# Will this change to a Trainium2 kernel pass its check?

The kernel runs 3 model parts in a row (dcn, ernie, nllbd) on the 8 cores of one Trainium2 chip. It is written with Tile and Bass and kept as a source tree under src/, which a build step joins into one file. The check builds it, runs it in the instruction-level simulator with the race detector on, and compares the outputs with a reference. The source before the change passes.

## The change

~~~diff
--- a/src/nllbd/memory.py
+++ b/src/nllbd/memory.py
@@ -4,12 +4,13 @@
 BF16 = mybir.dt.bfloat16
 def run(k, turned, banks):
     nc, n, t = k.nc, k.stream.get("nllbd.mem"), k.new("nllbd.mem.t")
-    for i in range(c.KT):
-        pt = k.arena.bank(turned[i % 2], (128, c.MEM_TILES, 128), BF16, name="turn")
-        for j in range(c.MEM_TILES):
-            nc.tensor.transpose(pt[:, j, :], n[:, j, i :: c.KT], k.ident[:])
-        (nc.scalar.copy if i % 2 else nc.vector.tensor_copy)(t[:, i, :], pt[:].rearrange("p t n -> p (t n)"))
-        if i == c.KT - 1:
+    for i in range(0, c.KT, 2):
+        pt = k.arena.bank(turned[i // 2 % 2], (128, 2, c.MEM_TILES, 128), BF16, name="turn")
+        for b in range(2):
+            for j in range(c.MEM_TILES):
+                nc.tensor.transpose(pt[:, b, j, :], n[:, j, i + b :: c.KT], k.ident[:])
+        nc.scalar.copy(t[:, i : i + 2, :], pt[:].rearrange("p b t n -> p b (t n)"))
+        if i == c.KT - 2:
             k.stream.release("nllbd.mem")
         yield
     proj.heads(k, proj.small(k, "ck"), t, "b_ck", k.new("nllbd.ck")[:], banks[0])
--- a/src/schedule.py
+++ b/src/schedule.py
@@ -69,6 +69,8 @@
         qkv.own(k)
         dcn_out.send(k, [0, 1, 2])
         qkv.peer(k)
+        k.nllbd_vec.cast(5)
+        nllbd_tables.mask(k)
         steps(k.memory, 1)
         work = other_work(k, late)
         fill = lambda gap: [work[step]() for step in FILL.get(gap, ())]
@@ -97,11 +99,10 @@
             next(work, None)
 def first_layer(k, me, other):
     nc = k.nc
-    warm.spin(k, 7, 36)
+    warm.spin(k, 7, 24)
     load.turn(k, 0)
     load.turn(k, 1)
-    k.dcn_vec.cast(6)
-    both(cross.Layer(k, 0, [0, 1]))
+    both(cross.Layer(k, 0, [0, 1]), lambda: k.dcn_vec.cast(6))
     d1 = deep.First(k, [2, 3, 4, 5])
     d1.part(0)
     d1.part(1)
@@ -130,20 +131,18 @@
         second.relu(bank, h2, "d2")
     norm.variance(k, 3)
     deep.share(k, "d3", h2, [6, 7])
+    norm.finish(k)
     third = deep.Own(k, "d3", h2, [0, 1, 2, 3], 1, "d3", "n")
     for m in range(dcn_config.KT):
         third.product(m)
-    k.nllbd_vec.cast(5)
-    nllbd_tables.mask(k)
-    k.memory = memory.run(k, [4, 5], [2, 3])
-    steps(k.memory, 8)
-    norm.finish(k)
     for m in range(dcn_config.KT):
         third.close(m)
-    warm.spin(k, 7, 30)
     norm.output(k, third.acc)
-def both(layer):
+    k.memory = memory.run(k, [6, 7], [2, 3])
+    steps(k.memory, 4)
+def both(layer, between=lambda: None):
     layer.part(0)
+    between()
     layer.part(1)
     layer.finish()
 def other_work(k, part):
~~~

## Review

The diff moves memory.run to banks 6 and 7, moves casts, shortens one warm spin and removes another, and reorders norm.finish. What does src/schedule.py show of the order of the steps around the first layer?

~~~text
$ cat -n src/schedule.py | sed -n '1,80p'
1	from contextlib import ExitStack
2	from concourse import mybir
3	from src.common import consts, norms, warm
4	from src.common.arena import Arena
5	from src.common.exchange import Exchange
6	from src.common.kernel import Kernel
7	from src.common.pipeline import Pipes
8	from src.common.spmd import Core
9	from src.common.stream import CALM, SLOT, SLOW, Stream
10	from src.dcn import config as dcn_config
11	from src.dcn import cross, deep, load, norm
12	from src.dcn import out as dcn_out
13	from src.dcn import plan as dcn_plan
14	from src.ernie import attention, mlp, oproj, qkv
15	from src.ernie import config as ernie_config
16	from src.ernie import out as ernie_out
17	from src.ernie import plan as ernie_plan
18	from src.ernie import tables as ernie_tables
19	from src.nllbd import config as nllbd_config
20	from src.nllbd import inputs, layer, memory
21	from src.nllbd import plan as nllbd_plan
22	from src.nllbd import tables as nllbd_tables
23	BF16 = mybir.dt.bfloat16
24	ET = mybir.EngineType
25	STAGES = [
26	    *("dcn.load", "dcn.c0", "dcn.d1", "dcn.c1", "dcn.d2", "dcn.d3", "ernie.qkv"),
27	    *("early.attn", "early.mlp", "nllbd.mem", "nllbd.run", "late.attn", "late.mlp"),
28	]
29	BESIDE = {
30	    "late.attn": {"early.attn", "early.mlp", "nllbd.mem", "nllbd.run"},
31	    "late.mlp": {"early.mlp", "nllbd.mem", "nllbd.run"},
32	}
33	RING = 27
34	def buffers():
35	    ring = [("ring", (128, RING * SLOT // 2), BF16, STAGES[0], STAGES[-1])]
36	    fixed = [(n, s, d, STAGES[0], STAGES[-1]) for n, s, d in consts.BUFFERS]
37	    return ring + fixed + dcn_plan.BUFFERS + ernie_plan.BUFFERS + nllbd_plan.BUFFERS
38	def shards():
39	    return dcn_config.shards() | ernie_config.shards() | nllbd_config.shards()
40	def run(tc, ins, outs):
41	    nc = tc.nc
42	    k = Kernel(tc, ins, outs)
43	    with ExitStack() as stack:
44	        k.arena = Arena(tc, STAGES, buffers(), BESIDE)
45	        k.arena.open(stack)
46	        k.y0 = nc.dram_tensor("y0_rank0", [1024, 1024], BF16)
47	        k.y1 = nc.dram_tensor("y1_rank0", [768, 1024], BF16)
48	        landing = dcn_plan.SHARED + ernie_plan.SHARED + nllbd_plan.SHARED
49	        for name in landing:
50	            k.new(name)
51	        shared = [k[n][:] for n in landing] + [k.y0[:, :], k.y1[:, :]]
52	        me, other = Core(nc.sync), Core(nc.scalar)
53	        x = load.tiles(k)
54	        load.fetch(k, x, 0, me, nc.sync)
55	        load.fetch(k, x, 1, other, nc.scalar)
56	        load.vectors(k, nc.scalar)
57	        k.pipes = Pipes(tc)
58	        k.stream = Stream(tc, k.arena.sbuf_pool, k.arena.where["ring"], RING, nc.sync)
59	        dcn = dcn_plan.loads(ins, me)
60	        k.stream.follow(dcn)
61	        consts.build(k)
62	        k.exchange = stack.enter_context(Exchange(tc, sems=26, shared=shared))
63	        norms.load_tables(k)
64	        stages(k, me, other)
65	def stages(k, me, other):
66	    with k.tc.manual_schedule(engines={ET.PE, ET.Activation, ET.DVE, ET.Pool, ET.SP}):
67	        first_layer(k, me, other)
68	        early, late = ernie_config.EARLY, ernie_config.LATE
69	        qkv.own(k)
70	        dcn_out.send(k, [0, 1, 2])
71	        qkv.peer(k)
72	        steps(k.memory, 1)
73	        work = other_work(k, late)
74	        fill = lambda gap: [work[step]() for step in FILL.get(gap, ())]
75	        front(k, early, fill)
76	        layer.run(k, [4, 5, 6, 7], fill, lambda: stored_early(k), lambda: stored_late(k, fill))
77	        k.exchange.finish()
78	FILL = {
79	    "mo": ["attend"] * 2,
80	    "x1": ["attend"] * 2,
~~~

The lines show that steps(k.memory, 1) follows qkv.peer, and that manual_schedule covers all five engines, so program order may be kept. Stage names and BESIDE of src/schedule.py are known, while placement is not. What does src/common/arena.py show of how banks and buffers are placed and guarded?

~~~text
$ cat -n src/common/arena.py | sed -n '1,80p'
1	from concourse import bass, mybir
2	LIMIT = 207 * 1024
3	BANKS = 8
4	BANK_BYTES = 2048
5	def _size(shape, dtype):
6	    n = mybir.dt.size(dtype)
7	    for d in shape[1:]:
8	        n *= d
9	    return -(-n // 64) * 64
10	class Arena:
11	    def __init__(self, tc, stages, buffers, beside):
12	        self.tc, self.where, self.specs, self.when = tc, {}, {}, {}
13	        place = {name: i for i, name in enumerate(stages)}
14	        for name, shape, dtype, first, last in buffers:
15	            assert name not in self.specs, name
16	            self.specs[name] = (shape, dtype)
17	            used = set(stages[place[first] : place[last] + 1])
18	            self.when[name] = used, used.union(*(beside.get(s, ()) for s in used))
19	        self._place()
20	    def _meet(self, a, b):
21	        (a, near_a), (b, near_b) = self.when[a], self.when[b]
22	        return bool(a & near_b or b & near_a)
23	    def _place(self):
24	        size = {n: _size(*spec) for n, spec in self.specs.items()}
25	        for name in sorted(size, key=lambda n: (-size[n], n)):
26	            at = 0
27	            for lo, hi in sorted((self.where[o], self.where[o] + size[o]) for o in self.where if self._meet(o, name)):
28	                if at + size[name] <= lo:
29	                    break
30	                at = max(at, hi)
31	            self.where[name] = at
32	        self.top = max(self.where[n] + size[n] for n in size)
33	        assert self.top <= LIMIT, f"SBUF plan needs {self.top} bytes per partition: {sorted((-s, n) for n, s in size.items())[:50]}"
34	    def open(self, stack):
35	        self.sbuf_pool = stack.enter_context(self.tc.tile_pool(name="arena", bufs=1))
36	        self.psum_pool = stack.enter_context(self.tc.tile_pool(name="banks", bufs=1, space=bass.MemoryType.PSUM))
37	    def sb(self, name):
38	        shape, dtype = self.specs[name]
39	        return self.sbuf_pool.tile(list(shape), dtype, name=name.replace(".", "_"), offset=self.where[name])
40	    def bank(self, index, shape, dtype=mybir.dt.float32, name="acc"):
41	        assert _size(shape, dtype) <= BANK_BYTES and index < BANKS, (index, shape)
42	        return self.psum_pool.tile(list(shape), dtype, name=name, offset=index * BANK_BYTES)
~~~

Three arena facts matter: bank size is 2048 bytes, the placement is by stage names, and tiles sit at fixed offsets. Hazards: bank size overflow, stage overlap of nllbd.mem.t and tables. What values of KT and MEM_TILES does src/nllbd/config.py set?

~~~text
$ cat -n src/nllbd/config.py | sed -n '1,60p'
1	POS = 96
2	PART = POS // 2
3	KT = 8
4	DIM = 64
5	HEADS = 2
6	OWN = HEADS * DIM
7	MEM = 384
8	MEM_TILES = MEM // 128
9	HIDDEN = 512
10	SCALE = 0.125
11	EPS = 1e-5
12	NEG = -(2.0**30)
13	ALL = ("core_a", "core_b", "hbm")
14	def shards():
15	    cols = (None, ALL)
16	    out = {f"nllbd_w_{n}": cols for n in ("q", "k", "v", "o", "cq", "ck", "cv", "co", "up")}
17	    out["nllbd_w_down"] = (ALL, None)
18	    out |= {f"nllbd_b_{n}": (ALL,) for n in ("q", "k", "v", "o", "cq", "ck", "cv", "co", "up", "down")}
19	    return out
~~~

Arena lines placed buffers by first and last stage but gave no spans. Which stages do the nllbd buffers carry in src/nllbd/plan.py?

~~~text
$ cat -n src/nllbd/plan.py | sed -n '1,80p'
1	from concourse import mybir
2	from src.common.stream import Load, packed
3	from src.nllbd import config as c
4	F32, BF16 = mybir.dt.float32, mybir.dt.bfloat16
5	ALL = (128, c.KT, c.POS)
6	WIDE = (c.POS, 1024)
7	NORMS = ("g_a", "b_a", "g_c", "b_c", "g_m", "b_m")
8	OWN = ("b_q", "b_k", "b_cq", "b_ck", "b_up")
9	BIAS_ROWS = ("b_v", "b_cv", "b_o", "b_co", "b_down")
10	ROWS = 8 * len(NORMS) + 4 + 8
11	SMALL = {"memory": ("ck", "cv"), "small": ("q", "k", "v", "o", "cq", "co")}
12	MEM, RUN = "dcn.d3", "nllbd.run"
13	BUFFERS = [
14	    ("nllbd.vec.raw", (6, 1664), BF16, "dcn.load", MEM),
15	    ("nllbd.vec.cols", (128, ROWS), F32, "dcn.load", RUN),
16	    ("nllbd.rows", (1, len(BIAS_ROWS), 128), BF16, "dcn.load", RUN),
17	    ("nllbd.tq", (c.POS, 1), F32, "dcn.load", MEM),
18	    ("nllbd.tk", (c.POS, c.POS), F32, "dcn.load", MEM),
19	    ("nllbd.mask", (c.POS, c.POS), BF16, "dcn.load", RUN),
20	    ("nllbd.mem.t", (128, c.KT, c.MEM), BF16, MEM, "ernie.qkv"),
21	    ("nllbd.ck", (128, c.MEM), BF16, MEM, RUN),
22	    ("nllbd.cv", (128, c.MEM_TILES, c.OWN), BF16, MEM, RUN),
23	    ("nllbd.take", WIDE, BF16, "dcn.load", RUN),
24	    ("nllbd.x1", WIDE, F32, RUN, RUN),
25	    ("nllbd.x2", WIDE, F32, RUN, RUN),
26	    ("nllbd.xn", WIDE, BF16, RUN, RUN),
27	    ("nllbd.bn", (c.POS, 2, 6), F32, RUN, RUN),
28	    ("nllbd.mv", (c.POS, 3), F32, RUN, RUN),
29	    ("nllbd.h", ALL, BF16, RUN, RUN),
30	    ("nllbd.qk", (128, 2, c.POS), BF16, RUN, RUN),
31	    ("nllbd.v", (c.POS, 1, c.OWN), BF16, RUN, RUN),
32	    ("nllbd.p", (c.POS, 2, c.MEM), BF16, RUN, RUN),
33	    ("nllbd.pt", (128, 2, c.MEM_TILES, c.POS), BF16, RUN, RUN),
34	    ("nllbd.tops", (c.POS, 4), F32, RUN, RUN),
35	    ("nllbd.work", (128, c.POS), F32, RUN, RUN),
36	    ("nllbd.mix", (128, 2, c.POS), BF16, RUN, RUN),
37	    ("nllbd.y", (c.POS, 3, c.OWN), BF16, RUN, RUN),
38	    ("nllbd.hid", (128, 4, c.POS), BF16, RUN, RUN),
39	    ("nllbd.part", (c.POS, 8, c.OWN), BF16, RUN, RUN),
40	    ("nllbd.out", WIDE, BF16, RUN, RUN),
41	]
42	LANDING = [
43	    *((f"nllbd.m{i}", ALL, BF16, "dcn.load", RUN) for i in range(2)),
44	    *((f"nllbd.y{i}", (c.POS, 8, c.OWN), BF16, "dcn.load", RUN) for i in range(3)),
45	    ("nllbd.parts", (c.POS, 8, c.OWN), BF16, "dcn.load", RUN),
46	]
47	BUFFERS += LANDING
48	SHARED = ["nllbd.take", *(name for name, *_ in LANDING)]
49	def loads(ins, core):
50	    w = {n: ins["nllbd_w_" + n] for names in (*SMALL.values(), ("up", "down")) for n in names}
51	    rows = {n: packed(a, c.KT) for n, a in w.items()}
52	    for n in ("o", "co"):
53	        rows[n] = w[n].rearrange("(k p) n -> p k n", p=128)
54	    rows["down"] = packed(w["down"], 4)
55	    def several(load):
56	        parts = [(lambda t, i=i: t[:, i], rows[n]) for i, n in enumerate(SMALL[load])]
57	        return Load("nllbd." + load, (len(parts), 8, 128), parts)
58	    up = Load("nllbd.up", (8, c.HIDDEN), [(lambda t: t[:], rows["up"])])
59	    down = Load("nllbd.down", (4, 1024), [(lambda t: t[:], rows["down"])])
60	    mem = ins["nllbd_mem"].rearrange("(t p) f -> p t f", p=128)
61	    return [Load("nllbd.mem", (c.MEM_TILES, 1024), [(lambda t: t[:], mem)]), several("memory"), several("small"), up, down]
~~~

MEM_TILES 3 gives bank use 2*3*128*2 = 1536 bytes, below 2048. plan.py ends nllbd.vec.raw, tq and tk at dcn.d3, while the change uses them after qkv.peer. What does src/nllbd/tables.py do with them?

~~~text
$ cat -n src/nllbd/tables.py | sed -n '1,50p'
1	import numpy as np
2	from concourse import mybir
3	from src.common.stream import fetch as fetch_group
4	from src.common.vectors import Vectors
5	from src.nllbd import config as c
6	from src.nllbd import plan
7	ALU = mybir.AluOpType
8	def vectors(k, engine):
9	    items = [(n, [k.ins["nllbd_" + n]], {"b_up": 4}.get(n, 8 if n in plan.NORMS else 1)) for n in plan.NORMS + plan.OWN]
10	    k.nllbd_vec = Vectors(k, "nllbd.vec", items, engine)
11	def fetch(k, engine):
12	    rows, tq = k.new("nllbd.rows"), k.new("nllbd.tq")
13	    moves = [(rows[:, i, :], k.ins["nllbd_" + n].rearrange("(o n) -> o n", o=1)) for i, n in enumerate(plan.BIAS_ROWS)]
14	    places = 2 * np.arange(c.PART)[None, :] + np.arange(2)[:, None]
15	    table = k.nc.inline_tensor(places.astype(np.float32).reshape(c.POS, 1))
16	    moves.append((tq[:], table[:, :]))
17	    fetch_group(k.tc, engine, k.tc.alloc_semaphore("nllbd_tables"), moves, [rows, tq])
18	def mask(k):
19	    for bias in ("b_q", "b_cq"):
20	        col = k.nllbd_vec.col(bias)
21	        k.nc.vector.tensor_scalar(col, col, c.SCALE, None, op0=ALU.mult)
22	    tk, m = k.new("nllbd.tk"), k.new("nllbd.mask")
23	    k.nc.gpsimd.iota(tk[:], pattern=[[1, 2], [2, c.PART]], base=0, channel_multiplier=0, allow_small_or_imprecise_dtypes=True)
24	    k.nc.vector.tensor_scalar(m[:], tk[:], k["nllbd.tq"][:], c.NEG, op0=ALU.is_gt, op1=ALU.mult)
~~~

tables.py imports Vectors from src/common/vectors.py and makes k.nllbd_vec with it. Which tiles, engines and banks does cast in src/common/vectors.py use?

~~~text
$ cat -n src/common/vectors.py | sed -n '1,60p'
1	from concourse import mybir
2	from src.common.stream import fetch
3	class Vectors:
4	    def __init__(self, k, name, items, engine):
5	        self.k, self.at, self.groups, moves = k, {}, [], []
6	        self.raw, self.tile = k.new(name + ".raw"), k.new(name + ".cols")
7	        self.short = k.new(name + ".short") if name + ".short" in k.arena.specs else None
8	        for key, views, m in items:
9	            if not self.groups or self.groups[-1][0] != m:
10	                self.groups.append([m, 0])
11	            g = len(self.groups) - 1
12	            self.at[key] = g, self.groups[g][1]
13	            for v in views:
14	                row = self.groups[g][1]
15	                moves.append((self.rows(g)[row : row + 1], v.rearrange("(o n) -> o n", o=1)))
16	                self.groups[g][1] += 1
17	        self.first = [0]
18	        for m, rows in self.groups:
19	            self.first.append(self.first[-1] + m * even(rows))
20	        fetch(k.tc, engine, k.tc.alloc_semaphore(name.replace(".", "_")), moves, [self.raw])
21	    def rows(self, g):
22	        at = 128 * sum(m for m, _ in self.groups[:g])
23	        return self.raw[:, at : at + 128 * self.groups[g][0]]
24	    def cast(self, bank):
25	        nc, n = self.k.nc, self.first[-1]
26	        pt = self.k.arena.bank(bank, (128, n), mybir.dt.bfloat16, name="turn")
27	        for g, (m, rows) in enumerate(self.groups):
28	            for b in range(m):
29	                at = self.first[g] + b * even(rows)
30	                nc.tensor.transpose(pt[:, at : at + rows], self.rows(g)[:rows, b::m], self.k.ident[:rows, :rows])
31	        for g, (m, rows) in enumerate(self.groups):
32	            blocks = slice(self.first[g], self.first[g + 1])
33	            tiles = [t[:, blocks].rearrange("p (m r) -> p m r", m=m)[:, :, :rows] for t in (pt, self.tile, self.short) if t]
34	            for out in tiles[1:]:
35	                nc.vector.tensor_copy(out, tiles[0])
36	    def place(self, key, index):
37	        g, row = self.at[key]
38	        view, b = divmod(index, self.groups[g][0])
39	        return self.first[g] + b * even(self.groups[g][1]) + row + view
40	    def col(self, key, index=0):
41	        i = self.place(key, index)
42	        return self.tile[:, i : i + 1]
43	    def row(self, key, index, n):
44	        at, step = self.place(key, index), even(self.groups[self.at[key][0]][1])
45	        return self.short[:, at : at + step * (n - 1) + 1 : step]
46	    def seed(self, accs, *keys):
47	        nc, ident = self.k.nc, self.k.ident
48	        for m in range(accs.blocks):
49	            for i, key in enumerate(keys):
50	                g, row = self.at[key]
51	                step, n = self.groups[g]
52	                pick = ident[:n, row : row + 1].broadcast_to([n, accs.used])
53	                start = i == 0 and accs.opens_bank(m)
54	                nc.tensor.matmul(accs(m), lhsT=self.rows(g)[:n, m::step], rhs=pick, start=start, stop=False)
55	def even(n):
56	    return n + n % 2
~~~

The nllbd stage spans are known. Which ernie buffers begin at ernie.qkv or live there, so that they may share bytes with nllbd.vec.raw, tq or tk?

~~~text
$ cat -n src/ernie/plan.py | sed -n '1,80p'
1	from concourse import mybir
2	from src.common.stream import Load, halves, packed
3	from src.common.spmd import span
4	from src.ernie import config as c
5	F32, BF16 = mybir.dt.float32, mybir.dt.bfloat16
6	BOTH = (128, 2 * c.KT, c.TOK)
7	QKV, ATTN = "ernie.qkv", "late.attn"
8	BUFFERS = [
9	    ("ernie.vec.raw", (4, 512), BF16, "dcn.load", "dcn.d3"),
10	    ("ernie.vec.cols", (128, 16), F32, "dcn.load", "late.mlp"),
11	    ("ernie.vec.short", (128, 16), BF16, "dcn.load", "late.mlp"),
12	    ("ernie.tab.n", (c.TILE, 4, c.DIM // 2), BF16, "dcn.load", "dcn.d3"),
13	    ("ernie.tab.d", (c.TILE, 4, c.DIM), BF16, "dcn.load", "dcn.d3"),
14	    ("ernie.tab", (128, 2, c.TOK), BF16, "dcn.load", QKV),
15	    ("ernie.tabr", (128, 2, c.TOK), F32, QKV, QKV),
16	    ("ernie.turn", (128, 128), BF16, "dcn.load", QKV),
17	    ("ernie.tq", (128, 2), F32, "dcn.load", "dcn.d3"),
18	    ("ernie.tk", (128, 4, c.KEYS), F32, "dcn.load", "dcn.d3"),
19	    ("ernie.mask", (128, 2, 4, c.KEYS), BF16, "dcn.load", ATTN),
20	    ("ernie.sq", BOTH, BF16, QKV, QKV),
21	    ("ernie.r", (128, c.TOK), F32, QKV, QKV),
22	    ("ernie.rs", (128, c.TOK), F32, QKV, QKV),
23	    ("ernie.gx", BOTH, BF16, QKV, QKV),
24	    ("ernie.k", (128, 1, c.TOK), BF16, QKV, "late.mlp"),
25	    ("ernie.vr", (128, c.TOK), BF16, QKV, QKV),
26	    ("ernie.vo", (c.KEYS, c.KEY_TILES, c.DIM), BF16, QKV, "late.mlp"),
27	    ("ernie.qs", (128, 2, 2, c.TOK), BF16, QKV, QKV),
28	    ("ernie.rope", (128, 2, 2, 2, c.TOK), BF16, QKV, QKV),
29	    ("ernie.keys", (128, 4, c.TOK), BF16, "dcn.load", ATTN),
30	    ("ernie.v", (128, c.KEY_TILES, c.DIM), BF16, "dcn.load", ATTN),
31	    ("ernie.q", (128, c.UNITS, c.HEADS, c.ROWS), BF16, QKV, ATTN),
32	    ("ernie.tops", (128, c.UNITS, 2), F32, QKV, ATTN),
33	]
34	SHARED = ["ernie.keys", "ernie.v"]
35	def part_buffers(part):
36	    n, tiles, name = part.n, part.units[0] // 2 + 1, part.name
37	    block = (128, c.KT, n)
38	    attn, rest = name + ".attn", name + ".mlp"
39	    own = [
40	        ("p", (128, 3, tiles, 128), BF16, attn, attn),
41	        ("pt", (128, 2, tiles, 128), BF16, attn, attn),
42	        ("work", (128, 128), F32, attn, attn),
43	        ("mo", (128, c.HEADS, n), BF16, attn, rest),
44	        ("x1", block, F32, rest, rest),
45	        ("x1o", block, BF16, rest, rest),
46	        ("gx", (128, 2 * c.KT, 2, n), BF16, rest, rest),
47	        ("sq", (128, 2 * c.KT, 2, n), BF16, rest, rest),
48	        ("r", (128, 2 * n), F32, rest, rest),
49	        ("act", (128, 2, 2, part.group, 2 * n), BF16, rest, rest),
50	        ("hid", (128, c.MT, 2 * n), BF16, rest, rest),
51	        ("part", (128, 2, 2, c.KT, n), BF16, rest, rest),
52	        ("yo", block, BF16, rest, rest),
53	        *((f"out{i}", (rows, c.HALF), BF16, rest, rest) for i, rows in enumerate(part.tiles)),
54	    ]
55	    landing = [("mp", (128, c.HEADS, n), BF16), ("x1p", (128, 3, c.KT, n), BF16), ("pp", (128, 4, c.KT, n), BF16)]
56	    own += [(s, shape, d, "dcn.load", rest) for s, shape, d in landing]
57	    return [(f"{name}.{s}", *spec) for s, *spec in own]
58	BUFFERS += part_buffers(c.EARLY) + part_buffers(c.LATE)
59	SHARED += [f"{p.name}.{s}" for p in (c.EARLY, c.LATE) for s in ("mp", "x1p", "pp")]
60	def loads(ins, core):
61	    w = {n: ins[f"ernie_w_{n}"] for n in ("q", "k", "v", "o", "gate", "up", "down")}
62	    own_first = list(enumerate(core.halves(c.HALF)))
63	    def rows(n, start):
64	        return packed(w[n][span(start, c.HALF), :], c.KT)
65	    kv = [(lambda t, h=h, i=i: t[:, h, i], rows(n, start)) for h, start in own_first for i, n in enumerate(("k", "v"))]
66	    out = [Load("ernie.kv", (2, 2, c.KT, c.DIM), kv), *halves("ernie.q", core, w["q"], c.HALF)]
67	    heads = [
68	        (lambda t, h=h: t[:, h * c.HEADS : (h + 1) * c.HEADS], w["o"][span(start, 1024), :].rearrange("(k p) n -> p k n", p=128))
69	        for h, start in enumerate(core.halves(1024))
70	    ]
71	    out.append(Load("ernie.o", (2 * c.HEADS, c.HALF), heads))
72	    for n in ("gate", "up"):
73	        parts = [(lambda t, h=h: t[:, h * c.KT : (h + 1) * c.KT], rows(n, start)) for h, start in own_first]
74	        out.append(Load("ernie." + n, (2 * c.KT, c.HIDDEN), parts))
75	    return out + [Load("ernie.down", (c.MT, 1024), [(lambda t: t[:], packed(w["down"], c.MT))])]
~~~

The schedule shows qkv.own and qkv.peer standing before the moved cast. Which tiles do they create, and which banks do they use in src/ernie/qkv.py?

~~~text
$ cat -n src/ernie/qkv.py | sed -n '1,80p'
1	from concourse import mybir
2	from src.common import norms
3	from src.common.matmul import Accumulators, blocked, project
4	from src.ernie import config as c
5	F32, BF16 = mybir.dt.float32, mybir.dt.bfloat16
6	ALU = mybir.AluOpType
7	KV, STAT, Q, ROT = 4, 5, (6, 7, 0, 1), (2, 3)
8	def own(k):
9	    k.new("ernie.gx"), k.new("ernie.sq")
10	    _scaled(k, 0, k["dcn.yo"][:, :, 64:])
11	    k.kv_acc = Accumulators(k, [KV], c.TOK, 2)
12	    _kv(k, 0)
13	def _scaled(k, half, x):
14	    gx, sq = (k[n][:, half * c.KT : (half + 1) * c.KT, :] for n in ("ernie.gx", "ernie.sq"))
15	    norms.gain_and_square(k, x, gx, sq, k.ernie_vec.row("g_a", half * c.KT, c.KT), busy=half == 1)
16	def _kv(k, half):
17	    w = k.stream.get("ernie.kv")[:, half].rearrange("p m k c -> p k m c")
18	    project(k, k.kv_acc, range(2), [(w, 0, k["ernie.gx"][:, half * c.KT :], c.KT)], first=half == 0, last=half == 1)
19	def _query(k, g):
20	    acc = Accumulators(k, [Q[g]], c.TOK, 2)
21	    w = [blocked(t[:]) for t in k.stream.both("ernie.q")]
22	    project(k, acc, range(2), [(w[h], 0, k["ernie.gx"][:, h * c.KT :], c.KT) for h in range(2)], column=2 * g)
23	    return acc.tiles[0][:]
24	def peer(k):
25	    nc = k.nc
26	    _scaled(k, 1, k["dcn.yp"][:])
27	    _kv(k, 1)
28	    r, tab = k.new("ernie.r"), k.new("ernie.tabr")
29	    ps = norms.column_sums(k, STAT, [k["ernie.sq"][:]], c.TOK)
30	    rs = k.new("ernie.rs")
31	    norms.rstd(k, r[:], ps[:], c.EPS, scale=1.0 / (2 * c.HALF), more=[(rs[:], k.root[:])])
32	    ahead = _query(k, 0)
33	    v = values(k, r)
34	    nc.vector.tensor_tensor(tab[:], k["ernie.tab"][:], norms.over(rs[:], 2), op=ALU.mult)
35	    own, copies, tmp = k.new("ernie.k"), k.new("ernie.qs"), k.new("ernie.rope")
36	    rope(k, own[:], k.kv_acc.tiles[0][:, 0:1, :], copies[:, 1, 0:1], tmp[:, 1, :, 0:1], ROT[1])
37	    k.stream.release("ernie.kv")
38	    keys, all_v = k["ernie.keys"], k["ernie.v"]
39	    k.exchange.gather_half(
40	        (lambda pair: keys[:, pair], own[:, 0]), (lambda pair: all_v[pair * c.KEYS : (pair + 1) * c.KEYS], v[:])
41	    )
42	    q = k.new("ernie.q")
43	    for g in range(4):
44	        raw, ahead = ahead, _query(k, g + 1) if g < 3 else None
45	        out = q[:, :, 2 * g : 2 * g + 2, :].rearrange("p s h n -> p h s n")
46	        rope(k, out, raw, copies[:, g % 2], tmp[:, g % 2], ROT[g % 2])
47	    k.stream.release("ernie.q.0", "ernie.q.1")
48	def values(k, r):
49	    raw, v = k.new("ernie.vr"), k.new("ernie.vo")
50	    k.nc.vector.tensor_tensor(raw[:], k.kv_acc(1), r[:], op=ALU.mult)
51	    pt = k.arena.bank(STAT, (c.KEYS, c.KEY_TILES, c.DIM), BF16, name="turn")
52	    for t in range(c.KEY_TILES):
53	        k.nc.tensor.transpose(pt[:, t, :], raw[:, t * c.KEYS : (t + 1) * c.KEYS], k.ident[:])
54	    k.nc.scalar.copy(v[:], pt[:])
55	    return v
56	def rope(k, out, raw, copy, tmp, bank):
57	    nc, tab, n = k.nc, k["ernie.tabr"], raw.shape[1]
58	    cos, sin = (norms.over(tab[:, i, :], n) for i in range(2))
59	    nc.scalar.copy(copy, raw)
60	    rot = k.arena.bank(bank, (128, n, c.TOK), F32, name="rot")
61	    for i in range(n):
62	        nc.tensor.matmul(rot[:, i, :], lhsT=k["ernie.turn"][:], rhs=copy[:, i, :], start=i == 0, stop=i == n - 1)
63	    a, b = tmp[:, 0], tmp[:, 1]
64	    nc.vector.tensor_tensor(a, raw, cos, op=ALU.mult)
65	    nc.vector.tensor_tensor(b, rot[:], sin, op=ALU.mult)
66	    if len(out.shape) == 4:
67	        a, b = (x.rearrange("p h (s n) -> p h s n", n=c.ROWS) for x in (a, b))
68	    nc.vector.tensor_tensor(out, a, b, op=ALU.add)
~~~

The lines show that Vectors.cast reads nllbd.vec.raw and mask reads nllbd.tq and writes nllbd.tk, all planned only until dcn.d3, while qkv.peer creates ernie.qkv tiles first. What do the docs say of tiles placed at an explicit offset and their overlaps?

~~~text
$ grep -rnE 'offset=|overlap|manual_schedule|bad read|deadlock' docs
(library or docs, not printed)
~~~

Placement depends on sizes in bytes, and the plan lines leave open the sizes that Arena._place sorts on. Which constants does src/ernie/config.py set, with the fields n, units and group?

~~~text
$ cat -n src/ernie/config.py | sed -n '1,40p'
1	from dataclasses import dataclass
2	STRIDE = 4
3	TOK = 192
4	TILE = 96
5	HALF = 512
6	KT = HALF // 128
7	HEADS = 8
8	DIM = 128
9	ROWS = 16
10	UNITS = TOK // ROWS
11	KEYS = 32
12	KEY_TILES = TOK // KEYS
13	HIDDEN = 768
14	MT = HIDDEN // 128
15	SCALE = 0.088388348
16	EPS = 1e-6
17	NEG = -(2.0**30)
18	@dataclass(frozen=True)
19	class Part:
20	    name: str
21	    first: int
22	    n: int
23	    group: int
24	    tiles: tuple
25	    @property
26	    def span(self):
27	        return slice(self.first, self.first + self.n)
28	    @property
29	    def units(self):
30	        return list(reversed(range(self.first // ROWS, (self.first + self.n) // ROWS)))
31	EARLY = Part("early", 0, 48, 3, (48,))
32	LATE = Part("late", 48, 144, 1, (72, 72))
33	def shards():
34	    die = ("core_b", "hbm")
35	    out = {f"ernie_w_{n}": (None, "hbm") for n in ("q", "k", "v", "o")}
36	    out |= {f"ernie_w_{n}": (None, die) for n in ("gate", "up")}
37	    return out | {"ernie_w_down": (die, None)}
38	def rows_of(view, first, n, at):
39	    return view.rearrange("(n s) f -> n s f", s=STRIDE)[first : first + n, at, :].rearrange("n o f -> n (o f)")
~~~

The docs grep pointed to 02-tile.md lines 48 to 65 on tile offsets and 184 on manual_schedule, which keeps the written order on each listed engine. What happens when a tile is used after another tile is written over its bytes?

~~~text
$ cat -n docs/trainium-docs/programming-models/02-tile.md | sed -n '46,68p'
(library or docs, not printed)
~~~

02-tile.md 48: a first write waits for the last use of tiles written earlier on its bytes. Placement above the ring end: nllbd.vec.raw 13824..17152, ernie.rope 13824..16896, ernie.sq 16896..19968. Which engines write ernie.sq and read it in src/common/norms.py?

~~~text
$ cat -n src/common/norms.py | sed -n '1,60p'
1	from concourse import mybir
2	ALU = mybir.AluOpType
3	ACT = mybir.ActivationFunctionType
4	TABLES = "natural_log_exp_and_others"
5	def load_tables(k):
6	    k.nc.scalar.preload_act_table_set(TABLES)
7	def rstd(k, work, var, eps, scale=1.0, out=None, more=()):
8	    k.nc.scalar.activation(work, var, ACT.Ln, bias=k.eps[eps][: work.shape[0], :], scale=scale)
9	    for view, factor in more:
10	        k.nc.scalar.activation(view, work, ACT.Exp, bias=factor, scale=-0.5)
11	    k.nc.scalar.activation(work if out is None else out, work, ACT.Exp, scale=-0.5)
12	def column_sums(k, bank, parts, width):
13	    ps = k.arena.bank(bank, (128, width), name="stat")
14	    blocks = [p[:, i, :] for p in parts for i in range(p.shape[1])]
15	    for i, x in enumerate(blocks):
16	        k.nc.tensor.matmul(ps[:], lhsT=k.ones[:], rhs=x, start=i == 0, stop=i == len(blocks) - 1)
17	    return ps
18	def gain_and_square(k, x, gx, sq, gain, busy=False):
19	    n, blocks, width = x.shape
20	    wide = gain.rearrange("p (b o) -> p b o", o=1).broadcast_to([n, blocks, width])
21	    k.nc.vector.tensor_tensor(gx, x, wide, op=ALU.mult)
22	    if busy:
23	        k.nc.vector.tensor_tensor(sq, x, x, op=ALU.mult)
24	    else:
25	        k.nc.scalar.activation(sq, x, ACT.Square)
26	def over(ap, n):
27	    return ap.rearrange("p (o w) -> p o w", o=1).broadcast_to([ap.shape[0], n, ap.shape[1]])
~~~

The lines name a writer: norms.py 25 squares ernie.sq on scalar in qkv.own, and line 16 reads it on tensor. Does the build refuse the changed kernel for the cycle with nllbd.vec.raw?

## Verdict

1. The change moves nllbd_vec.cast(5) and mask from before qkv.own to after qkv.peer; the plan still ends nllbd.vec.raw, tq and tk at dcn.d3 (src/nllbd/plan.py 14, 17, 18).
2. Arena._place, counted from the ring end: nllbd.vec.raw (1664*2 = 3328 bytes) does not fit 6144..9216 between nllbd.mem.t and late.pp, so takes 13824..17152. It does not meet stage ernie.qkv, so ernie.rope takes 13824..16896 and ernie.sq 16896..19968. They share 16896..17152 and more.
3. Before, the cast read raw before qkv.own wrote ernie.sq. Tile makes a first write wait for the last use of earlier written tiles on its bytes (02-tile.md 48).
4. Now the scalar square into ernie.sq (norms.py 25, qkv.own) waits for the transposes of cast (vectors.py 30). manual_schedule keeps these on PE behind column_sums in qkv.peer (norms.py 16), which reads ernie.sq. This cycle weighs most: the build likely stops with a deadlock.
5. Bank size: 2*3*128*2 = 1536, below 2048: closed. k.memory steps: 4 turns, then heads after the cast: closed. The bank waits on 6 and 7 follow the same rule of first writes, in an order where share has already ended.

Forecast: deadlock.

## The check

~~~text
tile_stack_dcn_ernie_nllbd.py: 39 modules, 1630 lines
E   concourse.bass_interp.DeadlockException: Deadlock detected!
E   Tile w_nllbd_down_2536 (needed by I-4889, InstRemoteWaitInc from src/common/stream.py:40) is waiting for a slot of tag 'offset=73728 bytes=8192 bufs=1 align_bytes=32' of pool 'arena' (bufs=1); live tiles on the bytes of that tag's free slots: w_nllbd_memory_1004.
E   Tile ernie_sq_1824 (needed by I-1826, InstActivation from src/common/norms.py:25) is waiting for a slot of tag 'offset=127488 bytes=3072 bufs=1 align_bytes=32' of pool 'arena' (bufs=1); live tiles on the bytes of that tag's free slots: nllbd_vec_raw_964.
E   If tiles on the same bytes must be live at the same time, give one of them other bytes, for example with offset= or a larger ring window.
Core 0 deadlocked waiting for tile slot w_nllbd_down_2536 (space=SB, bytes=1048576, tag=Some("offset=73728 bytes=8192 bufs=1 align_bytes=32_arena_95")) in I-4889
Core 0 deadlocked waiting for tile slot ernie_sq_1824 (space=SB, bytes=393216, tag=Some("offset=127488 bytes=3072 bufs=1 align_bytes=32_arena_95")) in I-1826
Core 0 deadlocked waiting for tile slot ernie_sq_1824 (space=SB, bytes=393216, tag=Some("offset=127488 bytes=3072 bufs=1 align_bytes=32_arena_95")) in I-1987
(cores stuck: [0]; every core's waits and its program are in check.log)
1 failed
~~~

## Finding the cause

The result named ernie_sq, at 127488 = 110592 + 16896, waiting for nllbd_vec_raw, and w_nllbd_down waiting for w_nllbd_memory. Where in src do the steps of k.memory run, so that the use of nllbd.mem.t and the weights has a known end?

~~~text
$ grep -rnE 'memory|mem\.t|nllbd\.tq|nllbd\.tk' src
src/nllbd/tables.py:12:    rows, tq = k.new("nllbd.rows"), k.new("nllbd.tq")
src/nllbd/tables.py:22:    tk, m = k.new("nllbd.tk"), k.new("nllbd.mask")
src/nllbd/tables.py:24:    k.nc.vector.tensor_scalar(m[:], tk[:], k["nllbd.tq"][:], c.NEG, op0=ALU.is_gt, op1=ALU.mult)
src/nllbd/plan.py:11:SMALL = {"memory": ("ck", "cv"), "small": ("q", "k", "v", "o", "cq", "co")}
src/nllbd/plan.py:17:    ("nllbd.tq", (c.POS, 1), F32, "dcn.load", MEM),
src/nllbd/plan.py:18:    ("nllbd.tk", (c.POS, c.POS), F32, "dcn.load", MEM),
src/nllbd/plan.py:20:    ("nllbd.mem.t", (128, c.KT, c.MEM), BF16, MEM, "ernie.qkv"),
src/nllbd/plan.py:61:    return [Load("nllbd.mem", (c.MEM_TILES, 1024), [(lambda t: t[:], mem)]), several("memory"), several("small"), up, down]
src/nllbd/memory.py:6:    nc, n, t = k.nc, k.stream.get("nllbd.mem"), k.new("nllbd.mem.t")
src/schedule.py:20:from src.nllbd import inputs, layer, memory
src/schedule.py:74:        steps(k.memory, 1)
src/schedule.py:141:    k.memory = memory.run(k, [6, 7], [2, 3])
src/schedule.py:142:    steps(k.memory, 4)
src/schedule.py:184:        steps(k.memory, 1)
src/schedule.py:185:    k.stream.release("nllbd.memory")
~~~

Which other instructions does check.log list as waiting, beyond ernie_sq and w_nllbd_down?

~~~text
$ grep -rnE 'waiting for|live tiles|Deadlock' check.log
2:Core 0, ins I-1842, InstTensorCopy from src/dcn/out.py:11 deadlocked waiting for instruction I-1826, InstActivation from src/common/norms.py:25 to start in instruction I-1842
3:Core 0, ins I-1849, InstTensorCopy from src/dcn/out.py:11 deadlocked waiting for instruction I-1842, InstTensorCopy from src/dcn/out.py:11 to start in instruction I-1849
4:Core 0, ins I-1856, InstTensorCopy from src/dcn/out.py:11 deadlocked waiting for instruction I-1849, InstTensorCopy from src/dcn/out.py:11 to start in instruction I-1856
5:Core 0, ins I-1857, BassTileSwitchBlock from src/common/exchange.py:18 deadlocked waiting for instruction I-1856, InstTensorCopy from src/dcn/out.py:11 to complete in instruction I-1857
6:Core 0, ins I-1857, BassTileSwitchBlock from src/common/exchange.py:18 deadlocked waiting for instruction I-1849, InstTensorCopy from src/dcn/out.py:11 to complete in instruction I-1857
7:Core 0, ins I-1857, BassTileSwitchBlock from src/common/exchange.py:18 deadlocked waiting for instruction I-1842, InstTensorCopy from src/dcn/out.py:11 to complete in instruction I-1857
8:Core 0, ins I-1999, InstMatmult from src/common/norms.py:16 deadlocked waiting for instruction I-1826, InstActivation from src/common/norms.py:25 to complete in instruction I-1999
9:Core 0, ins I-2000, InstMatmult from src/common/norms.py:16 deadlocked waiting for instruction I-1826, InstActivation from src/common/norms.py:25 to complete in instruction I-2000
10:Core 0, ins I-2000, InstMatmult from src/common/norms.py:16 deadlocked waiting for instruction I-1999, InstMatmult from src/common/norms.py:16 to start in instruction I-2000
11:Core 0, ins I-2001, InstMatmult from src/common/norms.py:16 deadlocked waiting for instruction I-1826, InstActivation from src/common/norms.py:25 to complete in instruction I-2001
12:Core 0, ins I-2001, InstMatmult from src/common/norms.py:16 deadlocked waiting for instruction I-2000, InstMatmult from src/common/norms.py:16 to start in instruction I-2001
13:Core 0, ins I-2002, InstMatmult from src/common/norms.py:16 deadlocked waiting for instruction I-1826, InstActivation from src/common/norms.py:25 to complete in instruction I-2002
14:Core 0, ins I-2002, InstMatmult from src/common/norms.py:16 deadlocked waiting for instruction I-2001, InstMatmult from src/common/norms.py:16 to start in instruction I-2002
15:Core 0, ins I-2003, InstMatmult from src/common/norms.py:16 deadlocked waiting for instruction I-1987, InstTensorTensor from src/common/norms.py:23 to complete in instruction I-2003
16:Core 0, ins I-2003, InstMatmult from src/common/norms.py:16 deadlocked waiting for instruction I-2002, InstMatmult from src/common/norms.py:16 to start in instruction I-2003
17:Core 0, ins I-2004, InstMatmult from src/common/norms.py:16 deadlocked waiting for instruction I-1987, InstTensorTensor from src/common/norms.py:23 to complete in instruction I-2004
[cut]
~~~

Of the schedule in its changed form, the diff shows only some hunks. What do lines 155 to 215 show of the later releases and the remaining memory steps?

~~~text
$ cat -n src/schedule.py | sed -n '140,215p'
140	    norm.output(k, third.acc)
141	    k.memory = memory.run(k, [6, 7], [2, 3])
142	    steps(k.memory, 4)
143	def both(layer, between=lambda: None):
144	    layer.part(0)
145	    between()
146	    layer.part(1)
147	    layer.finish()
148	def other_work(k, part):
149	    out = oproj.Output(k, part, [0, 1])
150	    up, down = mlp.Up(k, part, [(2, 3), (0, 1)]), mlp.Down(k, part, [[0, 1, 2, 3]] * 2)
151	    def norm():
152	        norms.load_tables(k)
153	        oproj.peer(k, part, 2)
154	    def half(i):
155	        down.product(i)
156	        down.keep(i)
157	    def send():
158	        down.exchange()
159	        k.stream.release(*("ernie." + n for n in ("o", "gate", "up", "down")))
160	    def add():
161	        down.add()
162	        ernie_out.turn(k, part, [0, 1, 2, 3])
163	        k.done2 = ernie_out.send(k, part)
164	    work = {"attend": lambda: steps(k.attention, 1), "own": lambda: out.product(0), "peer": lambda: out.product(1)}
165	    work |= {"send x1": out.send, "norm": norm, "send pp": send, "add": add}
166	    work |= {f"up {g}": lambda g=g: up.product(g) for g in up.groups}
167	    work |= {f"join {g} {g + 1}": lambda g=g: up.join(g, g + 1) for g in up.groups[::2]}
168	    return work | {f"down {i}": lambda i=i: half(i) for i in range(2)}
169	def store(k, i, done, gathered, rows):
170	    body = lambda: k.nc.sync.dma_start(out=k.outs[i][rows, :], in_=gathered[rows, :])
171	    k.exchange.on_rank0([(*done, gathered[:, :])], [ET.SP], body)
172	def stored_early(k):
173	    store(k, 0, k.done0, k.y0, slice(0, 1024))
174	    store(k, 1, k.done1, k.y1, slice(0, 192))
175	def stored_late(k, fill):
176	    fill("end")
177	    store(k, 1, k.done2, k.y1, slice(192, 768))
178	def front(k, part, fill):
179	    here = attention.Attention(k, part, [(4,), (5,)], [6], [7])
180	    late = attention.Attention(k, ernie_config.LATE, [(0, 1), (5, 6)], [2], [3])
181	    k.attention = attention.pipeline(k, [here, late])
182	    for i in range(len(here.units) + 2):
183	        steps(k.attention, 1)
184	        steps(k.memory, 1)
185	    k.stream.release("nllbd.memory")
186	    fill("mo")
187	    out = oproj.Output(k, part, [4])
188	    out.product(0)
189	    out.product(1)
190	    out.send()
191	    fill("x1")
192	    oproj.peer(k, part, 5)
193	    up = mlp.Up(k, part, [(6, 7), (4, 5)])
194	    up.product(0)
195	    up.join(0)
196	    fill("up")
197	    up.product(1)
198	    up.join(1)
199	    down = mlp.Down(k, part, [[6], [7]])
200	    for half in range(2):
201	        down.product(half)
202	        down.keep(half)
203	    down.exchange()
204	    fill("pp")
205	    down.add()
206	    ernie_out.turn(k, part, [4, 5])
207	    inputs.hand_over(k, k[part.name + ".out0"])
208	    k.done1 = ernie_out.send(k, part)
~~~

check.log shows the matmuls of column_sums waiting for I-1826, the square into ernie_sq, and the later matmuls waiting for them in order; schedule.py 184 holds the last steps of k.memory, 185 the release of nllbd.memory. Does a longer span for the three tiles clear both tile waits?

The scheduler names ernie_sq (norms.py 25, offset 127488 = 110592 + 16896) waiting for nllbd_vec_raw. The change moved k.nllbd_vec.cast(5) and nllbd_tables.mask(k) behind qkv.peer, but src/nllbd/plan.py ends nllbd.vec.raw at dcn.d3, so the arena puts ernie.sq partly on its bytes. The square of qkv.own waits for the last read of the raw tile, the PE transposes of cast. manual_schedule keeps those behind column_sums of qkv.peer, which waits for the square (check.log 8). w_nllbd_down waits for w_nllbd_memory, whose last readers, the memory steps in front, stand behind the same block, so this is likely a consequence. nllbd.tq and nllbd.tk have the same outdated end, since mask uses both.

~~~diff
--- a/src/nllbd/plan.py
+++ b/src/nllbd/plan.py
@@ -11,11 +11,11 @@
 SMALL = {"memory": ("ck", "cv"), "small": ("q", "k", "v", "o", "cq", "co")}
 MEM, RUN = "dcn.d3", "nllbd.run"
 BUFFERS = [
-    ("nllbd.vec.raw", (6, 1664), BF16, "dcn.load", MEM),
+    ("nllbd.vec.raw", (6, 1664), BF16, "dcn.load", "ernie.qkv"),
     ("nllbd.vec.cols", (128, ROWS), F32, "dcn.load", RUN),
     ("nllbd.rows", (1, len(BIAS_ROWS), 128), BF16, "dcn.load", RUN),
-    ("nllbd.tq", (c.POS, 1), F32, "dcn.load", MEM),
-    ("nllbd.tk", (c.POS, c.POS), F32, "dcn.load", MEM),
+    ("nllbd.tq", (c.POS, 1), F32, "dcn.load", "ernie.qkv"),
+    ("nllbd.tk", (c.POS, c.POS), F32, "dcn.load", "ernie.qkv"),
     ("nllbd.mask", (c.POS, c.POS), BF16, "dcn.load", RUN),
     ("nllbd.mem.t", (128, c.KT, c.MEM), BF16, MEM, "ernie.qkv"),
     ("nllbd.ck", (128, c.MEM), BF16, MEM, RUN),
~~~

The arena gives the three tiles bytes that no ernie.qkv tile shares, the total likely stays below the limit of 207 KiB, the build likely finds no cycle, and the kernel likely passes on 8 cores with outputs that match the reference.

~~~text
tile_stack_dcn_ernie_nllbd.py: 39 modules, 1630 lines
Relative error of output 0 in the simulator: 4.450e-03
Relative error of output 1 in the simulator: 5.392e-03
Relative error of output 2 in the simulator: 6.300e-03
1 passed
~~~

The fix was run again with one part left out at a time (lines of the changed kernel):
- src/nllbd/plan.py:14: needed; without it: E   concourse.bass_interp.DeadlockException: Deadlock detected!
- src/nllbd/plan.py:17: not needed, the check passes without it.

What is left of the fix, which passes:

~~~diff
--- a/src/nllbd/plan.py
+++ b/src/nllbd/plan.py
@@ -11,7 +11,7 @@
 SMALL = {"memory": ("ck", "cv"), "small": ("q", "k", "v", "o", "cq", "co")}
 MEM, RUN = "dcn.d3", "nllbd.run"
 BUFFERS = [
-    ("nllbd.vec.raw", (6, 1664), BF16, "dcn.load", MEM),
+    ("nllbd.vec.raw", (6, 1664), BF16, "dcn.load", "ernie.qkv"),
     ("nllbd.vec.cols", (128, ROWS), F32, "dcn.load", RUN),
     ("nllbd.rows", (1, len(BIAS_ROWS), 128), BF16, "dcn.load", RUN),
     ("nllbd.tq", (c.POS, 1), F32, "dcn.load", MEM),
~~~

## Why

The change put k.nllbd_vec.cast(5) after qkv.peer in src/schedule.py, while src/nllbd/plan.py still ended nllbd.vec.raw at dcn.d3, so ernie.sq lay partly on its bytes. The square into ernie.sq in qkv.own (src/common/norms.py 25) waited for the raw tile, which the PE transposes of the cast had still to read. These are written after the column_sums matmuls of qkv.peer, inside a manual_schedule that lists PE, and check.log 8 shows such a matmul waiting for the square. Ending only nllbd.vec.raw at ernie.qkv passed; without that line the build deadlocked. No run isolated the wait of w_nllbd_down.

In these runs, casting nllbd.vec.raw after qkv.peer failed with its span ending at dcn.d3; casting before qkv.own, or extending the span to ernie.qkv, held.

Read before the verdict: src/schedule.py:1-80, src/common/arena.py:1-80, src/nllbd/config.py:1-60, src/nllbd/plan.py:1-80, src/nllbd/tables.py:1-50, src/common/vectors.py:1-60, src/ernie/plan.py:1-80, src/ernie/qkv.py:1-80, src/ernie/config.py:1-40, docs/trainium-docs/programming-models/02-tile.md:46-68, src/common/norms.py:1-60.
